# Will this change to a Trainium2 kernel pass its check?

The kernel runs 3 model parts in a row (ditl, mixerb, mamba370) on the 8 cores of one Trainium2 chip. It is written with Tile and Bass and kept as a source tree under src/, which a build step joins into one file. The check builds it, runs it in the instruction-level simulator with the race detector on, and compares the outputs with a reference. The source before the change passes.

## The change

~~~diff
--- a/src/common/memory_map.py
+++ b/src/common/memory_map.py
@@ -76,8 +76,10 @@
     _x = _put(f"x{_i}", [128, 1024], BF16, "boot", "norm1", at=110_208 if _i == 0 else None)
 _put("xh", [128, 4, 1024], BF16, "norm1", "norm1")
 _put("hT", [128, 8, 512], BF16, "norm1", "qkv")
-WORK = _put("qz", [128, 2, 512], BF16, "boot", "attn") - 2048
-_put("kz", [128, 2, 512], BF16, "boot", "attn")
+WORK = _put("qz_b", [128, 2, 256], BF16, "boot", "attn") - 1024
+_put("qz_a", [128, 2, 256], BF16, "boot", "attn")
+for _n in "01":
+    _put("kz_" + _n, [128, 512], BF16, "boot", "attn")
 _put("val", [128, 4, 2, 66], BF16, "boot", "attn")
 for _i in range(2):
     _put(f"probT_{_i}", [128, 4, 256], BF16, "attn", "attn")
--- a/src/ditl/attention.py
+++ b/src/ditl/attention.py
@@ -10,24 +10,26 @@
     sb, pe, act, dve = prog.sb, prog.pe, prog.act, prog.dve
     with prog.section("attention") as sec:
         a = Attention(prog, sec)
-        a.scores(0, 1)
-        v = [qkv.values(prog, sec, j) for j in (0, 1)]
-        a.scores(2, 3)
-        v.append(qkv.values(prog, sec, 2))
+        a.scores(0, 1, 2)
+        v = [qkv.values(prog, sec, 0)]
+        a.scores(3)
         a.rows(0)
-        v.append(qkv.values(prog, sec, 3))
+        v.append(qkv.values(prog, sec, 1))
         a.exponentials(0)
         a.rows(1)
-        rest = mod.rest(prog, sec)
-        a.ready = qkv.copy_values(prog, v[-1])
+        v.append(qkv.values(prog, sec, 2))
+        first = qkv.copy_values(prog, 0, v[1])
         a.exponentials(1)
-        a.scores(4, 5)
-        a.lent = own.turn(prog, sec, a.filled[1])
+        v.append(qkv.values(prog, sec, 3))
+        a.ready = qkv.copy_values(prog, 1, v[3])
+        rest = mod.rest(prog, sec, first)
         a.values(0, rest)
         a.values(1)
         a.scale("b")
+        a.scores(4, 5)
+        a.turn("b")
+        a.lent = own.turn(prog, sec, a.filled[1])
         a.scores(6, 7)
-        a.turn("b")
         for group in (2, 3):
             a.rows(group)
             a.exponentials(group)
@@ -35,22 +37,22 @@
             a.values(group)
         a.scale("a")
         a.turn("a")
-        sec.hold(pe, sb("qz"), sb("kz"), sb("val"), sb("ident"), sb("neg_max"), *prog.both("probT"), *prog.both("mix"))
-        sec.hold(act, sb("qz"), *prog.both("probT"), *prog.banks.pairs)
-        sec.hold(dve, sb("stat2"), sb("neg_max"), *prog.both("mix"), *prog.banks.pairs)
+        sec.hold(pe, sb("qz_b"), sb("qz_a"), *prog.both("kz"), sb("val"), sb("ident"), sb("neg_max"), *prog.both("probT"), *prog.both("mix"))
+        sec.hold(act, sb("qz_b"), sb("qz_a"), *prog.both("probT"), *prog.banks.pairs)
+        sec.hold(dve, sb("stat2"), sb("neg_max"), sb("val"), *prog.both("mix"), *prog.banks.pairs)
 class Attention:
     def __init__(self, prog, sec):
         self.prog, self.sec = prog, sec
         self.max, self.filled, self.exped, self.valued, self.scaled, self.sent = {}, {}, {}, {}, {}, {}
         self.tiles = 0
-    def cols(self, group):
-        return slice(HALF, 2 * HALF) if group < 2 else slice(0, HALF)
+    def queries(self, group):
+        return self.prog.sb("qz_b" if group < 2 else "qz_a")[:, group % 2, :]
     def scores(self, *units):
         prog, nc, sb, pe, dve = self.prog, self.prog.nc, self.prog.sb, self.prog.pe, self.prog.dve
         for u in units:
             (qt, head), out = UNITS[u], prog.banks.f32(S_BANKS[u % 3])
             pe.after(self.max.get(u - 3), self.filled.get((u - 3) // 2), self.lent if u == 6 else None)
-            m = pe.up(nc.tensor.matmul(out, sb("qz")[:, head, qt * 128 : (qt + 1) * 128], sb("kz")[:, head, :], start=True, stop=True))
+            m = pe.up(nc.tensor.matmul(out, self.queries(u // 2)[:, qt % 2 * 128 : (qt % 2 + 1) * 128], sb(f"kz_{head}")[:], start=True, stop=True))
             dve.after(m)
             self.max[u] = dve.up(nc.vector.tensor_reduce(sb("neg_max")[:, u : u + 1], out, X, ALU.max, negate=True))
     def rows(self, group):
@@ -61,7 +63,7 @@
             u = 2 * group + i
             inst = nc.tensor.matmul(bank[at : at + 1, i * 128 : (i + 1) * 128], sb("neg_max")[:, u : u + 1], sb("ident")[:], start=True, stop=True)
         act.after(pe.up(inst))
-        self.filled[group] = act.up(nc.scalar.copy(sb("qz")[at : at + 1, group % 2, self.cols(group)], bank[at : at + 1, 0:HALF]))
+        self.filled[group] = act.up(nc.scalar.copy(self.queries(group)[at : at + 1, :], bank[at : at + 1, 0:HALF]))
     def exponentials(self, group):
         prog, nc, sb, pe, act, head = self.prog, self.prog.nc, self.prog.sb, self.prog.pe, self.prog.act, group % 2
         prob = sb(f"probT_{head}")
@@ -73,7 +75,7 @@
             pe.after(self.exped.get(n - 3))
             for i in range(2):
                 kt = 2 * pair + i
-                inst = nc.tensor.matmul(out[:, i * HALF : (i + 1) * HALF], sb("kz")[:, head, kt * 128 : (kt + 1) * 128], sb("qz")[:, head, self.cols(group)],
+                inst = nc.tensor.matmul(out[:, i * HALF : (i + 1) * HALF], sb(f"kz_{head}")[:, kt * 128 : (kt + 1) * 128], self.queries(group),
                                         start=True, stop=True)
             act.after(pe.up(inst), self.valued.get(group - 2))
             self.exped[n] = act.up(nc.scalar.activation(prob[:, 2 * pair : 2 * pair + 2, :].rearrange("p k q -> p (k q)"), out, ACTF.Exp))
--- a/src/ditl/mod.py
+++ b/src/ditl/mod.py
@@ -2,7 +2,7 @@
 from src.common import idle
 ALU, X = mybir.AluOpType, mybir.AxisListType.X
 BANK, COND_BANK = 6, 4
-REST_BANK = 7
+REST_BANK = 6
 FIRST = {"a": 0, "b": 16}
 def project(prog, sec):
     nc, sb, pe, act = prog.nc, prog.sb, prog.pe, prog.act
@@ -23,8 +23,9 @@
     m = act.up(nc.scalar.copy(mine[:], ps[:, 0 : mine.shape[1]]))
     sec.free(m, mine, prog.banks.pair(BANK // 2))
     idle.table(prog, "exp")
-def rest(prog, sec):
+def rest(prog, sec, free):
     nc, sb = prog.nc, prog.sb
+    prog.pe.after(free)
     w, cond, mine, ps = sb("w_mod_b"), sb("cond"), sb("mod_mine_b"), prog.banks.f32(REST_BANK)
     for g in range(mine.shape[1]):
         inst = nc.tensor.matmul(ps[:, g : g + 1], w[:, g * 128 : (g + 1) * 128], cond[:], start=True, stop=True)
--- a/src/ditl/qkv.py
+++ b/src/ditl/qkv.py
@@ -3,8 +3,8 @@
 from src.ditl.mod import add_up, view
 from src.ditl.config import B_K, B_Q, FT, HALF, QK_SCALE, SCALE1, SHIFT1
 ALU, ACTF = mybir.AluOpType, mybir.ActivationFunctionType
-Q_BANK, K_BANK, V_BANK = 4, 7, 6
-WARM_BANK = 5
+Q_BANK, K_BANK, V_BANKS = 4, 5, (6, 7)
+WARM_BANK = 7
 ON_ACT = (2, 3, 7)
 HEADS = (slice(0, 64), slice(64, 128))
 def project(prog):
@@ -41,40 +41,46 @@
         place(prog, sec, q, k, mq)
 def place(prog, sec, q, k, ready):
     nc, sb, act, dve = prog.nc, prog.sb, prog.act, prog.dve
-    qz, kz, col, eighth = sb("qz"), sb("kz"), sb("col_a"), sb("b_q8")
+    kz, col, eighth = prog.both("kz"), sb("col_a"), sb("b_q8")
     act.after(act.up(nc.scalar.activation(eighth[:], col[:, B_Q : B_Q + 1], ACTF.Copy, scale=QK_SCALE)), ready)
     dve.after(ready)
-    for head, rows in enumerate(HEADS):
-        m_k = act.up(nc.scalar.activation(kz[rows, head, :], k[rows, :], ACTF.Identity, bias=col[rows, B_K : B_K + 1]))
-        m_q = dve.up(nc.vector.tensor_scalar(qz[rows, head, HALF:], q[rows, HALF:], col[rows, B_Q : B_Q + 1], QK_SCALE, ALU.add, ALU.mult))
+    def query(half, head):
+        rows, cols = HEADS[head], slice(HALF, 2 * HALF) if half == "b" else slice(0, HALF)
+        return act.up(nc.scalar.activation(sb("qz_" + half)[rows, head, :], q[rows, cols], ACTF.Identity, bias=eighth[rows, :], scale=QK_SCALE))
+    low, high = HEADS
+    sec.free(act.up(nc.scalar.activation(kz[0][low, :], k[low, :], ACTF.Identity, bias=col[low, B_K : B_K + 1])), kz[0])
+    m_q = dve.up(nc.vector.tensor_scalar(sb("qz_b")[low, 0, :], q[low, HALF:], col[low, B_Q : B_Q + 1], QK_SCALE, ALU.add, ALU.mult))
+    sec.free(m_q, sb("qz_b"))
+    m_k = dve.up(nc.vector.tensor_scalar(kz[1][high, :], k[high, :], col[high, B_K : B_K + 1], None, ALU.add))
+    sec.free(m_k, kz[1])
+    sec.free(query("b", 1), sb("qz_b"))
     act.after(m_q)
-    for head, rows in enumerate(HEADS):
-        m = act.up(nc.scalar.activation(qz[rows, head, 0:HALF], q[rows, 0:HALF], ACTF.Identity, bias=eighth[rows, :], scale=QK_SCALE))
-    sec.free(m_k, kz, prog.banks.pair(K_BANK // 2))
-    sec.free(m_q, qz)
-    sec.free(m, qz, prog.banks.pair(Q_BANK // 2), eighth)
-    for lane, mark in ((act, m), (dve, m_q)):
-        sec.free(mark, sb("mod"), col)
+    query("a", 0)
+    m = query("a", 1)
+    sec.free(m, sb("qz_a"))
+    sec.hold(dve, prog.banks.pair(K_BANK // 2), col, sb("mod"))
+    sec.hold(act, prog.banks.pair(Q_BANK // 2), prog.banks.pair(K_BANK // 2), eighth, sb("mod"), col)
 def values(prog, sec, j):
     nc, sb, pe = prog.nc, prog.sb, prog.pe
-    hT, out = sb("hT"), prog.banks.f32(V_BANK)[:, j * 128 : (j + 1) * 128]
+    hT, out = sb("hT"), prog.banks.f32(V_BANKS[j // 2])[:, j % 2 * 128 : (j % 2 + 1) * 128]
     nc.tensor.matmul(out, sb("ones_row")[0:1, 0:128], sb("b_v")[:], start=True, stop=False)
     for ft in range(FT):
         inst = nc.tensor.matmul(out, hT[:, ft, j * 128 : (j + 1) * 128], sb("w_v")[:, ft, :], start=False, stop=ft == FT - 1)
     m = pe.up(inst)
-    sec.free(m, hT, sb("w_v"), sb("b_v"), sb("ones_row"), prog.banks.pair(V_BANK // 2))
+    sec.free(m, hT, sb("w_v"), sb("b_v"), sb("ones_row"))
     return m
-def copy_values(prog, ready):
-    dst, src = prog.sb("val")[:, :, :, 0:64], prog.banks.f32(V_BANK).rearrange("p (j h e) -> p j h e", j=4, h=2)
+def copy_values(prog, i, ready):
+    dst, src = prog.sb("val")[:, 2 * i : 2 * i + 2, :, 0:64], prog.banks.f32(V_BANKS[i])[:, 0:256].rearrange("p (j h e) -> p j h e", j=2, h=2)
     prog.dve.after(ready)
     return prog.dve.up(prog.nc.vector.tensor_copy(dst, src))
 def frame(prog):
-    nc, pool, qz, kz, val = prog.nc, prog.pool, prog.sb("qz"), prog.sb("kz"), prog.sb("val")
+    nc, sb, pool, kz, val = prog.nc, prog.sb, prog.pool, prog.both("kz"), prog.sb("val")
     with prog.section("frame") as sec:
         for head, rows in enumerate(reversed(HEADS)):
-            nc.gpsimd.memset(qz[rows, head, :], 0.0)
-            pool.after(pool.up(nc.gpsimd.memset(kz[rows, head, :], 0.0)))
-            nc.gpsimd.memset(kz[rows.start : rows.start + 1, head, :], 1.0)
+            for half in "ba":
+                nc.gpsimd.memset(sb("qz_" + half)[rows, head, :], 0.0)
+            pool.after(pool.up(nc.gpsimd.memset(kz[head][rows, :], 0.0)))
+            nc.gpsimd.memset(kz[head][rows.start : rows.start + 1, :], 1.0)
         m = pool.up(nc.gpsimd.memset(val[:, :, :, 64:65], 1.0))
-        sec.free(m, qz, kz, val)
+        sec.free(m, sb("qz_b"), sb("qz_a"), *kz, val)
 
~~~

## Review

The diff moves the K bank from 7 to 5, the V bank from 6 alone to 6 and 7, the warm bank to 7, and splits the qz and kz tiles. This look reads src/ditl/qkv.py, the file of the largest hunk. Which banks does the projection write, under which waits, and what does place free for later sections?

~~~text
$ cat -n src/ditl/qkv.py | sed -n '1,80p'
1	from concourse import mybir
2	from src.common import idle
3	from src.ditl.mod import add_up, view
4	from src.ditl.config import B_K, B_Q, FT, HALF, QK_SCALE, SCALE1, SHIFT1
5	ALU, ACTF = mybir.AluOpType, mybir.ActivationFunctionType
6	Q_BANK, K_BANK, V_BANK = 4, 7, 6
7	WARM_BANK = 5
8	ON_ACT = (2, 3, 7)
9	HEADS = (slice(0, 64), slice(64, 128))
10	def project(prog):
11	    nc, sb, banks = prog.nc, prog.sb, prog.banks
12	    pe, act, dve = prog.pe, prog.act, prog.dve
13	    hT, mod, col = sb("hT"), view(prog), sb("col_a")
14	    with prog.section("qkv") as sec:
15	        ready = add_up(prog, sec, "a")
16	        act.after(ready)
17	        dve.after(ready)
18	        made = []
19	        for ft in range(FT):
20	            src = banks.b16(ft // 2)[:, ft % 2 * 512 : (ft % 2 + 1) * 512]
21	            scale, shift = mod[:, SCALE1, ft : ft + 1], mod[:, SHIFT1, ft : ft + 1]
22	            if ft in ON_ACT:
23	                act.after(made[6] if ft == 7 else None)
24	                made.append(act.up(nc.scalar.activation(hT[:, ft, :], src, ACTF.Identity, bias=shift, scale=scale)))
25	            else:
26	                made.append(dve.up(nc.vector.tensor_scalar(hT[:, ft, :], src, scale, shift, ALU.mult, ALU.add)))
27	        sec.free(made[3], banks.pair(0))
28	        sec.free(made[1], banks.pair(0))
29	        sec.free(made[7], banks.pair(1))
30	        sec.free(made[5], banks.pair(1))
31	        idle.keep_warm(prog, sec, WARM_BANK, 2)
32	        q, k = banks.f32(Q_BANK), banks.f32(K_BANK)
33	        for ft in range(FT):
34	            pe.after(made[ft])
35	            nc.tensor.matmul(k, sb("w_k")[:, ft, :], hT[:, ft, :], start=ft == 0, stop=ft == FT - 1)
36	            inst = nc.tensor.matmul(q, sb("w_q")[:, ft, :], hT[:, ft, :], start=ft == 0, stop=ft == FT - 1)
37	        mq = pe.up(inst)
38	        sec.free(mq, sb("w_q"), sb("w_k"))
39	        for made_last in (made[6], made[7]):
40	            sec.free(made_last, hT)
41	        place(prog, sec, q, k, mq)
42	def place(prog, sec, q, k, ready):
43	    nc, sb, act, dve = prog.nc, prog.sb, prog.act, prog.dve
44	    qz, kz, col, eighth = sb("qz"), sb("kz"), sb("col_a"), sb("b_q8")
45	    act.after(act.up(nc.scalar.activation(eighth[:], col[:, B_Q : B_Q + 1], ACTF.Copy, scale=QK_SCALE)), ready)
46	    dve.after(ready)
47	    for head, rows in enumerate(HEADS):
48	        m_k = act.up(nc.scalar.activation(kz[rows, head, :], k[rows, :], ACTF.Identity, bias=col[rows, B_K : B_K + 1]))
49	        m_q = dve.up(nc.vector.tensor_scalar(qz[rows, head, HALF:], q[rows, HALF:], col[rows, B_Q : B_Q + 1], QK_SCALE, ALU.add, ALU.mult))
50	    act.after(m_q)
51	    for head, rows in enumerate(HEADS):
52	        m = act.up(nc.scalar.activation(qz[rows, head, 0:HALF], q[rows, 0:HALF], ACTF.Identity, bias=eighth[rows, :], scale=QK_SCALE))
53	    sec.free(m_k, kz, prog.banks.pair(K_BANK // 2))
54	    sec.free(m_q, qz)
55	    sec.free(m, qz, prog.banks.pair(Q_BANK // 2), eighth)
56	    for lane, mark in ((act, m), (dve, m_q)):
57	        sec.free(mark, sb("mod"), col)
58	def values(prog, sec, j):
59	    nc, sb, pe = prog.nc, prog.sb, prog.pe
60	    hT, out = sb("hT"), prog.banks.f32(V_BANK)[:, j * 128 : (j + 1) * 128]
61	    nc.tensor.matmul(out, sb("ones_row")[0:1, 0:128], sb("b_v")[:], start=True, stop=False)
62	    for ft in range(FT):
63	        inst = nc.tensor.matmul(out, hT[:, ft, j * 128 : (j + 1) * 128], sb("w_v")[:, ft, :], start=False, stop=ft == FT - 1)
64	    m = pe.up(inst)
65	    sec.free(m, hT, sb("w_v"), sb("b_v"), sb("ones_row"), prog.banks.pair(V_BANK // 2))
66	    return m
67	def copy_values(prog, ready):
68	    dst, src = prog.sb("val")[:, :, :, 0:64], prog.banks.f32(V_BANK).rearrange("p (j h e) -> p j h e", j=4, h=2)
69	    prog.dve.after(ready)
70	    return prog.dve.up(prog.nc.vector.tensor_copy(dst, src))
71	def frame(prog):
72	    nc, pool, qz, kz, val = prog.nc, prog.pool, prog.sb("qz"), prog.sb("kz"), prog.sb("val")
73	    with prog.section("frame") as sec:
74	        for head, rows in enumerate(reversed(HEADS)):
75	            nc.gpsimd.memset(qz[rows, head, :], 0.0)
76	            pool.after(pool.up(nc.gpsimd.memset(kz[rows, head, :], 0.0)))
77	            nc.gpsimd.memset(kz[rows.start : rows.start + 1, head, :], 1.0)
78	        m = pool.up(nc.gpsimd.memset(val[:, :, :, 64:65], 1.0))
79	        sec.free(m, qz, kz, val)
~~~

The projection writes Q in bank 4 and K in bank 7 before the change, with idle.keep_warm on bank 5 ahead of it (lines 31 to 36); line 53 frees K's pair 3, line 55 Q's pair 2, and line 65 pair 3 again after the value products. The diff moves rest, turn and the scores in src/ditl/attention.py. Which score banks and pair banks does this file use, and what waits does each use have?

~~~text
$ cat -n src/ditl/attention.py | sed -n '1,80p'
1	from concourse import mybir
2	from src.ditl import mod, own, qkv
3	from src.ditl.config import HALF, ROW_AT
4	ALU, ACTF = mybir.AluOpType, mybir.ActivationFunctionType
5	X = mybir.AxisListType.X
6	UNITS = [(qt, head) for half in (1, 0) for head in (0, 1) for qt in (2 * half, 2 * half + 1)]
7	S_BANKS, ST_BANKS, O_BANKS = (0, 1, 2), (3, 4, 5), (6, 7)
8	TURN_AT = 256
9	def attend(prog):
10	    sb, pe, act, dve = prog.sb, prog.pe, prog.act, prog.dve
11	    with prog.section("attention") as sec:
12	        a = Attention(prog, sec)
13	        a.scores(0, 1)
14	        v = [qkv.values(prog, sec, j) for j in (0, 1)]
15	        a.scores(2, 3)
16	        v.append(qkv.values(prog, sec, 2))
17	        a.rows(0)
18	        v.append(qkv.values(prog, sec, 3))
19	        a.exponentials(0)
20	        a.rows(1)
21	        rest = mod.rest(prog, sec)
22	        a.ready = qkv.copy_values(prog, v[-1])
23	        a.exponentials(1)
24	        a.scores(4, 5)
25	        a.lent = own.turn(prog, sec, a.filled[1])
26	        a.values(0, rest)
27	        a.values(1)
28	        a.scale("b")
29	        a.scores(6, 7)
30	        a.turn("b")
31	        for group in (2, 3):
32	            a.rows(group)
33	            a.exponentials(group)
34	        for group in (2, 3):
35	            a.values(group)
36	        a.scale("a")
37	        a.turn("a")
38	        sec.hold(pe, sb("qz"), sb("kz"), sb("val"), sb("ident"), sb("neg_max"), *prog.both("probT"), *prog.both("mix"))
39	        sec.hold(act, sb("qz"), *prog.both("probT"), *prog.banks.pairs)
40	        sec.hold(dve, sb("stat2"), sb("neg_max"), *prog.both("mix"), *prog.banks.pairs)
41	class Attention:
42	    def __init__(self, prog, sec):
43	        self.prog, self.sec = prog, sec
44	        self.max, self.filled, self.exped, self.valued, self.scaled, self.sent = {}, {}, {}, {}, {}, {}
45	        self.tiles = 0
46	    def cols(self, group):
47	        return slice(HALF, 2 * HALF) if group < 2 else slice(0, HALF)
48	    def scores(self, *units):
49	        prog, nc, sb, pe, dve = self.prog, self.prog.nc, self.prog.sb, self.prog.pe, self.prog.dve
50	        for u in units:
51	            (qt, head), out = UNITS[u], prog.banks.f32(S_BANKS[u % 3])
52	            pe.after(self.max.get(u - 3), self.filled.get((u - 3) // 2), self.lent if u == 6 else None)
53	            m = pe.up(nc.tensor.matmul(out, sb("qz")[:, head, qt * 128 : (qt + 1) * 128], sb("kz")[:, head, :], start=True, stop=True))
54	            dve.after(m)
55	            self.max[u] = dve.up(nc.vector.tensor_reduce(sb("neg_max")[:, u : u + 1], out, X, ALU.max, negate=True))
56	    def rows(self, group):
57	        prog, nc, sb, pe, act = self.prog, self.prog.nc, self.prog.sb, self.prog.pe, self.prog.act
58	        at, bank = ROW_AT[group % 2], prog.banks.f32(S_BANKS[(2 * group + 1) % 3])
59	        pe.after(self.max[2 * group + 1])
60	        for i in range(2):
61	            u = 2 * group + i
62	            inst = nc.tensor.matmul(bank[at : at + 1, i * 128 : (i + 1) * 128], sb("neg_max")[:, u : u + 1], sb("ident")[:], start=True, stop=True)
63	        act.after(pe.up(inst))
64	        self.filled[group] = act.up(nc.scalar.copy(sb("qz")[at : at + 1, group % 2, self.cols(group)], bank[at : at + 1, 0:HALF]))
65	    def exponentials(self, group):
66	        prog, nc, sb, pe, act, head = self.prog, self.prog.nc, self.prog.sb, self.prog.pe, self.prog.act, group % 2
67	        prob = sb(f"probT_{head}")
68	        pe.after(self.filled[group])
69	        for pair in range(2):
70	            n = self.tiles
71	            self.tiles += 1
72	            out = prog.banks.f32(ST_BANKS[n % 3])
73	            pe.after(self.exped.get(n - 3))
74	            for i in range(2):
75	                kt = 2 * pair + i
76	                inst = nc.tensor.matmul(out[:, i * HALF : (i + 1) * HALF], sb("kz")[:, head, kt * 128 : (kt + 1) * 128], sb("qz")[:, head, self.cols(group)],
77	                                        start=True, stop=True)
78	            act.after(pe.up(inst), self.valued.get(group - 2))
79	            self.exped[n] = act.up(nc.scalar.activation(prob[:, 2 * pair : 2 * pair + 2, :].rearrange("p k q -> p (k q)"), out, ACTF.Exp))
80	    def values(self, group, *free):
~~~

Lines 31 and 53 to 57 of src/ditl/qkv.py name prog.banks, banks.pair, sec.free and idle.keep_warm, whose definitions are not shown there. Where in src/ are the banks, the free and hold calls, and the helper both defined, and who else touches banks.f32, b16 or pair?

~~~text
$ grep -rnE 'def (free|hold|section|after|up|both|sb|pair|f32|b16|keep_warm|table|turn)\b|BANK|banks\.(f32|b16|pair|pairs)' src
src/ditl/norm1.py:7:WARM_BANK, COLUMN_BANK = 4, 7
src/ditl/norm1.py:8:BANKS = range(4)
src/ditl/norm1.py:25:        idle.keep_warm(prog, sec, WARM_BANK, 6)
src/ditl/norm1.py:31:                inst = nc.tensor.transpose(prog.banks.b16(ft // 2)[:, c : c + 128], xh[:, j, ft * 128 : (ft + 1) * 128], sb("ident")[:])
src/ditl/norm1.py:33:                idle.keep_warm(prog, sec, WARM_BANK, 3)
src/ditl/norm1.py:35:                consts.turn_columns(prog, sec, "a", COLUMN_BANK)
src/ditl/norm1.py:38:        sec.free(pe.up(inst), xh, sb("ident"), prog.banks.pair(0), prog.banks.pair(1))
src/ditl/proj.py:9:BANKS = {"b": (0, 1), "a": (4, 5)}
src/ditl/proj.py:10:SUM_BANK, SQUARE_BANK, WARM_BANK = 2, 3, 6
src/ditl/proj.py:16:        idle.keep_warm(prog, sec, WARM_BANK, 1)
src/ditl/proj.py:17:        centered = center(prog, sec, sb("h2_b"), sb("x1h_b"), SUM_BANK, rounded)
src/ditl/proj.py:20:        rooted = deviation(prog, sec, sb("root_b"), range(FT), EPS, SQUARE_BANK, squared)
src/ditl/proj.py:25:        centered = center(prog, sec, sb("h2_a"), sb("x1h_a"), SUM_BANK, rounded)
src/ditl/proj.py:28:        idle.keep_warm(prog, sec, WARM_BANK, 2)
src/ditl/proj.py:29:        deviation(prog, sec, sb("root_a"), range(FT), EPS, SQUARE_BANK, squared, rooted)
src/ditl/proj.py:30:        idle.keep_warm(prog, sec, WARM_BANK, 6)
src/ditl/proj.py:37:        out = prog.banks.f32(BANKS[half][i // 4])[:, i % 4 * OWN : (i % 4 + 1) * OWN]
src/ditl/proj.py:41:        out = prog.banks.f32(BANKS[half][b])
src/ditl/proj.py:56:        att = prog.banks.f32(BANKS[half][b])[:, 0:128].rearrange("p (f t) -> p f t", f=4)
src/ditl/proj.py:60:    sec.free(rounded, prog.banks.pair(BANKS[half][0] // 2))
src/ditl/mod.py:4:BANK, COND_BANK = 6, 4
src/ditl/mod.py:5:REST_BANK = 7
src/ditl/mod.py:9:    w, cond, mine, ps = sb("w_mod_a"), sb("cond"), sb("mod_mine_a"), prog.banks.f32(BANK)
src/ditl/mod.py:11:    row, col = sb("cond_in"), prog.banks.f32(COND_BANK)[:, 0:1]
src/ditl/mod.py:16:    sec.free(m, prog.banks.pair(COND_BANK // 2))
src/ditl/mod.py:24:    sec.free(m, mine, prog.banks.pair(BANK // 2))
src/ditl/mod.py:28:    w, cond, mine, ps = sb("w_mod_b"), sb("cond"), sb("mod_mine_b"), prog.banks.f32(REST_BANK)
src/ditl/fold.py:5:BANK = 7
src/ditl/fold.py:20:    w, out, shift = sb("w_up"), prog.banks.f32(BANK)[:, 0:4], sb("shift2")
src/ditl/fold.py:28:    sec.free(m, sb("b_up"), sb("col_a"), prog.banks.pair(BANK // 2))
src/ditl/own.py:5:BANK = 0
src/ditl/own.py:6:def turn(prog, sec, free):
src/ditl/own.py:8:    xo, xoT, bank = sb("xo"), sb("xoT"), prog.banks.b16(BANK)
src/ditl/finish.py:8:BANK, ROW_BANKS = 5, (3, 4)
src/ditl/finish.py:12:    out = prog.banks.f32(BANK)[:, 0 : FT * OWN]
src/ditl/finish.py:18:        sec.free(m, prog.banks.pair(BANK // 2))
src/ditl/finish.py:26:        turn_rows(prog, sec, parts, rows, ROW_BANKS, (prog.act, prog.act if half == "b" else prog.dve))
src/ditl/attention.py:7:S_BANKS, ST_BANKS, O_BANKS = (0, 1, 2), (3, 4, 5), (6, 7)
src/ditl/attention.py:39:        sec.hold(act, sb("qz"), *prog.both("probT"), *prog.banks.pairs)
src/ditl/attention.py:40:        sec.hold(dve, sb("stat2"), sb("neg_max"), *prog.both("mix"), *prog.banks.pairs)
(170 lines in all)
~~~

The grep over src/ printed part of the list: norm1 writes banks 0 to 3 with COLUMN_BANK 7, own.turn uses bank 0, and mod.project uses banks 6 and 4. Lines 50 to 79 of src/ditl/attention.py wait per unit, group or tile; values, scale and turn were not reached. Do self.values, with rest and self.ready, and the reordered scale and turn wait correctly on O_BANKS 6 and 7?

~~~text
$ cat -n src/ditl/attention.py | sed -n '80,130p'
80	    def values(self, group, *free):
81	        prog, nc, sb, pe, head = self.prog, self.prog.nc, self.prog.sb, self.prog.pe, group % 2
82	        prob = sb(f"probT_{head}")
83	        pe.after(self.exped[2 * group + 1], self.ready, *free)
84	        for i in range(2):
85	            pe.after(self.sent.get(i) if group == 2 else None)
86	            out = prog.banks.f32(O_BANKS[i])[:, head * 66 : head * 66 + 65]
87	            for kt in range(4):
88	                inst = nc.tensor.matmul(out, prob[:, kt, i * 128 : (i + 1) * 128], sb("val")[:, kt, head, 0:65], start=kt == 0, stop=kt == 3)
89	        self.valued[group] = pe.up(inst)
90	    def scale(self, half):
91	        prog, nc, sb, dve = self.prog, self.prog.nc, self.prog.sb, self.prog.dve
92	        dve.after(self.valued[1 if half == "b" else 3])
93	        for i in range(2):
94	            out = prog.banks.f32(O_BANKS[i])[:, 0:132].rearrange("p (h e) -> p h e", h=2)
95	            inv = sb("stat2")[:, 2 * i : 2 * i + 2]
96	            dve.after(dve.up(nc.vector.reciprocal(inv, out[:, :, 64])))
97	            self.scaled[i] = dve.up(nc.vector.tensor_tensor(sb(f"mix_{i}")[:].rearrange("p (h e) -> p h e", h=2), out[:, :, 0:64],
98	                                                            inv.unsqueeze(2).to_broadcast([128, 2, 64]), ALU.mult))
99	    def turn(self, half):
100	        prog, nc, sb, pe, dve = self.prog, self.prog.nc, self.prog.sb, self.prog.pe, self.prog.dve
101	        dest = sb("mixT_" + half)
102	        for i in range(2):
103	            out = prog.banks.b16(O_BANKS[i])[:, 2 * TURN_AT : 2 * TURN_AT + 128]
104	            pe.after(self.scaled[i])
105	            dve.after(pe.up(nc.tensor.transpose(out, sb(f"mix_{i}")[:], sb("ident")[:])))
106	            self.sent[i] = dve.up(nc.vector.tensor_copy(dest[:, 4 * i : 4 * i + 4, :].rearrange("p r t -> p (r t)"), out))
107	        self.sec.free(self.sent[1], dest)
~~~

Lines 83 to 88 of src/ditl/attention.py make PE wait on the last exp, self.ready and the rest mark before writing banks 6 and 7, and lines 92 and 104 order scale and turn by marks. The rest mark and prog.banks.pair come from elsewhere. How does prog.banks, in src/common/banks.py, lay out pairs and banks?

~~~text
$ cat -n src/common/banks.py | sed -n '1,50p'
1	from concourse import mybir
2	F32, BF16 = mybir.dt.float32, mybir.dt.bfloat16
3	WORDS = 512
4	class Banks:
5	    def __init__(self, nc):
6	        self.pairs = [nc.alloc_psum_tensor(f"pair{i}", [128, 2 * WORDS], F32) for i in range(4)]
7	    def pair(self, i):
8	        return self.pairs[i]
9	    def f32(self, bank):
10	        return self.pairs[bank // 2][:, bank % 2 * WORDS : (bank % 2 + 1) * WORDS]
11	    def b16(self, bank):
12	        return self.f32(bank).bitcast(BF16)
13	    def wide(self, i, cols):
14	        return self.pairs[i][:].rearrange("p (b c) -> p b c", b=2)[:, :, :cols]
~~~

The diff moves REST_BANK in src/ditl/mod.py from 7 to 6 and adds a wait on first, the mark of the first value copy. Who copies the rest result out of bank 6, which mark does rest return, and what does mod.project leave in bank pair 3?

~~~text
$ cat -n src/ditl/mod.py | sed -n '1,60p'
1	from concourse import mybir
2	from src.common import idle
3	ALU, X = mybir.AluOpType, mybir.AxisListType.X
4	BANK, COND_BANK = 6, 4
5	REST_BANK = 7
6	FIRST = {"a": 0, "b": 16}
7	def project(prog, sec):
8	    nc, sb, pe, act = prog.nc, prog.sb, prog.pe, prog.act
9	    w, cond, mine, ps = sb("w_mod_a"), sb("cond"), sb("mod_mine_a"), prog.banks.f32(BANK)
10	    idle.table(prog, "silu")
11	    row, col = sb("cond_in"), prog.banks.f32(COND_BANK)[:, 0:1]
12	    m = pe.up(nc.tensor.matmul(col, row[:], sb("ones_row")[0:1, 0:1], start=True, stop=True))
13	    sec.free(m, row, sb("ones_row"))
14	    act.after(m)
15	    m = act.up(nc.scalar.activation(cond[:], col, mybir.ActivationFunctionType.Silu))
16	    sec.free(m, prog.banks.pair(COND_BANK // 2))
17	    pe.after(m)
18	    for g in range(mine.shape[1]):
19	        inst = nc.tensor.matmul(ps[:, g : g + 1], w[:, g * 128 : (g + 1) * 128], cond[:], start=True, stop=True)
20	    m = pe.up(inst)
21	    sec.free(m, w, cond)
22	    act.after(m)
23	    m = act.up(nc.scalar.copy(mine[:], ps[:, 0 : mine.shape[1]]))
24	    sec.free(m, mine, prog.banks.pair(BANK // 2))
25	    idle.table(prog, "exp")
26	def rest(prog, sec):
27	    nc, sb = prog.nc, prog.sb
28	    w, cond, mine, ps = sb("w_mod_b"), sb("cond"), sb("mod_mine_b"), prog.banks.f32(REST_BANK)
29	    for g in range(mine.shape[1]):
30	        inst = nc.tensor.matmul(ps[:, g : g + 1], w[:, g * 128 : (g + 1) * 128], cond[:], start=True, stop=True)
31	    m = prog.pe.up(inst)
32	    sec.free(m, w, cond)
33	    prog.act.after(m)
34	    m = prog.act.up(nc.scalar.copy(mine[:], ps[:, 0 : mine.shape[1]]))
35	    sec.free(m, mine)
36	    return m
37	def add_up(prog, sec, part):
38	    nc, sb, dve = prog.nc, prog.sb, prog.dve
39	    every, first = sb("mod_all_" + part), FIRST[part]
40	    out = sb("mod")[:, first : first + every.shape[2]]
41	    dve.after(dve.up(nc.vector.tensor_reduce(out, every[:].rearrange("p r g -> p g r"), X, ALU.add)))
42	    m = dve.up(nc.vector.tensor_tensor(out, out, sb("col_m")[:, first : first + every.shape[2]], ALU.add))
43	    sec.free(m, every, sb("col_m"), sb("mod"))
44	    return m
45	def first(prog):
46	    with prog.section("mod_a") as sec:
47	        project(prog, sec)
48	def add_rest(prog):
49	    with prog.section("mod_sum") as sec:
50	        add_up(prog, sec, "b")
51	def add_ones(prog):
52	    nc, col, pool = prog.nc, prog.sb("col_m"), prog.pool
53	    with prog.section("mod_ones") as sec:
54	        for c in (1, 4):
55	            m = pool.up(nc.gpsimd.tensor_scalar(col[:, 8 * c : 8 * c + 8], col[:, 8 * c : 8 * c + 8], 1.0, None, ALU.add))
56	        sec.free(m, col)
57	def view(prog):
58	    return prog.sb("mod")[:].rearrange("p (c t) -> p c t", c=6)
~~~

Banks are halves of four pair tensors; rest returns the ACT copy mark, which values(0) awaits. What section, free and hold do, and what keep_warm does, decides whether K in bank 5 and warming in bank 7 are ordered after norm1. In which files do they and the put table stand?

~~~text
$ grep -rnE 'def (free|hold|section|after|up|both|sb|keep_warm|_put|turn_columns|__enter__|__exit__)\b|^class |sb\("(val|xoT?|mix)|"(qz|kz)' src
src/ditl/proj.py:31:        sec.hold(pe, sb("w_o"), sb("mix_all_b"), sb("mix_all_a"), sb("b_o_row"), sb("ones_row"))
src/ditl/proj.py:32:        sec.hold(dve, sb("mod"), sb("xoT"))
src/ditl/proj.py:34:    nc, pe, w, mix = prog.nc, prog.pe, prog.sb("w_o"), prog.sb("mix_all_" + half)
src/ditl/proj.py:59:        rounded = dve.up(nc.vector.tensor_tensor(x1h[:, tiles, :], x1[:, tiles, :], sb("xoT")[:, tiles, own_of(half)], ALU.add))
src/ditl/proj.py:64:    sec.free(dve.up(prog.nc.vector.tensor_tensor(x1[:], x1[:], prog.sb("xoT")[:, :, own_of(half)], ALU.add)), x1)
src/ditl/plan.py:15:        prog.exchange.scatter("mix_" + half, prog.sb("mixT_" + half))
src/ditl/own.py:8:    xo, xoT, bank = sb("xo"), sb("xoT"), prog.banks.b16(BANK)
src/ditl/attention.py:38:        sec.hold(pe, sb("qz"), sb("kz"), sb("val"), sb("ident"), sb("neg_max"), *prog.both("probT"), *prog.both("mix"))
src/ditl/attention.py:39:        sec.hold(act, sb("qz"), *prog.both("probT"), *prog.banks.pairs)
src/ditl/attention.py:41:class Attention:
src/ditl/attention.py:53:            m = pe.up(nc.tensor.matmul(out, sb("qz")[:, head, qt * 128 : (qt + 1) * 128], sb("kz")[:, head, :], start=True, stop=True))
src/ditl/attention.py:64:        self.filled[group] = act.up(nc.scalar.copy(sb("qz")[at : at + 1, group % 2, self.cols(group)], bank[at : at + 1, 0:HALF]))
src/ditl/attention.py:76:                inst = nc.tensor.matmul(out[:, i * HALF : (i + 1) * HALF], sb("kz")[:, head, kt * 128 : (kt + 1) * 128], sb("qz")[:, head, self.cols(group)],
src/ditl/attention.py:88:                inst = nc.tensor.matmul(out, prob[:, kt, i * 128 : (i + 1) * 128], sb("val")[:, kt, head, 0:65], start=kt == 0, stop=kt == 3)
src/ditl/attention.py:101:        dest = sb("mixT_" + half)
src/ditl/ffn.py:8:def both(prog, half):
src/ditl/ffn.py:11:def up(prog, half):
src/ditl/loads.py:29:    own = [(sb("xo")[32 * i : 32 * i + 32, :], ins["ditl_x"][bass.ds(pid * 32 + 256 * i, 32), :]) for i in range(2)]
src/ditl/loads.py:30:    return [(sb("xo"), own)]
src/ditl/qkv.py:44:    qz, kz, col, eighth = sb("qz"), sb("kz"), sb("col_a"), sb("b_q8")
src/ditl/qkv.py:68:    dst, src = prog.sb("val")[:, :, :, 0:64], prog.banks.f32(V_BANK).rearrange("p (j h e) -> p j h e", j=4, h=2)
src/ditl/qkv.py:72:    nc, pool, qz, kz, val = prog.nc, prog.pool, prog.sb("qz"), prog.sb("kz"), prog.sb("val")
src/mixerb/channel_mix.py:11:    def up(m):
src/common/idle.py:4:def keep_warm(prog, sec, bank, n):
src/common/arena.py:16:class Arena:
src/common/banks.py:4:class Banks:
src/common/stream.py:2:class Queue:
src/common/stream.py:8:class Stream:
src/common/lanes.py:2:class Lane:
src/common/lanes.py:6:    def up(self, inst):
src/common/lanes.py:10:    def after(self, *marks):
src/common/lanes.py:14:class Section:
src/common/lanes.py:17:    def __enter__(self):
src/common/lanes.py:23:    def free(self, mark, *tensors):
src/common/lanes.py:25:    def hold(self, lane, *tensors):
src/common/lanes.py:29:    def __exit__(self, kind, value, trace):
src/common/memory_map.py:12:def _put(name, shape, dtype, born, dies, at=None):
src/common/memory_map.py:79:WORK = _put("qz", [128, 2, 512], BF16, "boot", "attn") - 2048
src/common/memory_map.py:80:_put("kz", [128, 2, 512], BF16, "boot", "attn")
src/common/consts.py:35:def turn_columns(prog, sec, name, bank):
(46 lines in all)
~~~

The grep places Lane and Section in src/common/lanes.py from line 2, keep_warm in src/common/idle.py line 4, and the tile table in src/common/memory_map.py. Section.free takes a mark and tensors, and hold a lane. Does a later section wait on every freed mark of a tensor, or on the last write of a tensor only?

~~~text
$ cat -n src/common/lanes.py | sed -n '1,50p'
1	ENGINES = ("pe", "act", "dve", "pool")
2	class Lane:
3	    def __init__(self, tc, name, engine):
4	        self.name, self.eng, self.n = name, engine, 0
5	        self.sem = tc.alloc_semaphore("lane_" + name)
6	    def up(self, inst):
7	        inst.then_inc(self.sem, 1)
8	        self.n += 1
9	        return (self, self.n)
10	    def after(self, *marks):
11	        for m in marks:
12	            if m is not None:
13	                self.eng.wait_ge(m[0].sem, m[1])
14	class Section:
15	    def __init__(self, prog, name):
16	        self.prog, self.name, self.done, self.held = prog, name, {}, []
17	    def __enter__(self):
18	        for lane in self.prog.lanes:
19	            lane.n = 0
20	        self.guard = self.prog.tc.tile_critical(name=self.name, done=self.done)
21	        self.guard.__enter__()
22	        return self
23	    def free(self, mark, *tensors):
24	        self.done.setdefault((mark[0].sem, mark[1]), []).extend(t[:] for t in tensors)
25	    def hold(self, lane, *tensors):
26	        self.held.append((lane, tensors))
27	    def loaded(self, sem, count, *tensors):
28	        self.done.setdefault((sem, count), []).extend(t[:] for t in tensors)
29	    def __exit__(self, kind, value, trace):
30	        if kind is None:
31	            for lane, tensors in [h for h in self.held if h[0].n]:
32	                self.free((lane, lane.n), *tensors)
33	            for lane in self.prog.lanes:
34	                if lane.n:
35	                    self.done.setdefault((lane.sem, lane.n), [])
36	        return self.guard.__exit__(kind, value, trace)
37	def make_lanes(tc):
38	    nc = tc.nc
39	    return [Lane(tc, n, e) for n, e in zip(ENGINES, (nc.tensor, nc.scalar, nc.vector, nc.gpsimd))]
~~~

Lines 23 to 35 of src/common/lanes.py hand marks to tile_critical; they do not show what a later section awaits, so that stays open. The diff puts value products 1, 2 and 3 after rows(0) and 2 and 3 after exponentials(0), which writes probT_0. In src/common/memory_map.py, do hT, w_v or b_v share bytes with probT, mix or neg_max, and does the split keep offsets?

~~~text
$ cat -n src/common/memory_map.py | sed -n '1,80p'
1	from concourse import mybir
2	ORDER = (
3	    "boot", "mod", "norm1", "qkv", "attn", "proj", "ffn", "fin",
4	    "tok0", "chan0", "sum0", "tok1", "chan1", "sum1",
5	    "min", "mixing", "mout", "msum", "end",
6	)
7	PHASE = {name: i for i, name in enumerate(ORDER)}
8	F32, BF16 = mybir.dt.float32, mybir.dt.bfloat16
9	SLAB = 212_000
10	BUFFERS = {}
11	_at = {"next": 0}
12	def _put(name, shape, dtype, born, dies, at=None):
13	    size = 4 if dtype == F32 else 2
14	    for d in shape[1:]:
15	        size *= d
16	    off = _at["next"] if at is None else at
17	    BUFFERS[name] = (off, shape, dtype, PHASE[born], PHASE[dies])
18	    _at["next"] = off + size + -size % 32
19	    return _at["next"]
20	_put("ident", [128, 128], BF16, "boot", "end", at=0)
21	_put("zeros", [128, 512], BF16, "boot", "end")
22	_put("steps", [128, 256], BF16, "boot", "end")
23	_put("mask", [128, 128], BF16, "boot", "end")
24	_put("ones", [128, 128], BF16, "boot", "end")
25	_put("td_own", [128, 2, 3, 32], BF16, "boot", "sum1")
26	_put("b_td_own", [1, 2, 32], BF16, "boot", "sum1")
27	_put("b_v", [1, 128], BF16, "boot", "qkv")
28	_put("one", [1, 1], F32, "boot", "end")
29	_put("rms_mine", [128, 32], F32, "sum1", "min")
30	_put("rate", [128, 4], F32, "sum1", "mixing")
31	_put("ones_row", [1, 512], BF16, "boot", "end")
32	_put("vec_a", [14, 128], BF16, "boot", "attn")
33	_put("vec_m", [48, 128], BF16, "boot", "mod")
34	_put("vec_b", [74, 128], BF16, "boot", "attn")
35	_put("col_a", [128, 14], F32, "boot", "end")
36	_put("col_m", [128, 48], F32, "boot", "qkv")
37	_put("col_b", [128, 74], F32, "boot", "end")
38	_put("eps", [128, 2], F32, "boot", "end")
39	_put("power", [128, 2], F32, "boot", "end")
40	_put("heads", [128, 12], BF16, "boot", "end")
41	_put("cond_in", [1, 128], BF16, "boot", "mod")
42	_put("cond", [128, 1], BF16, "mod", "mod")
43	_put("mod_mine_a", [128, 16], F32, "mod", "mod")
44	_put("mod_mine_b", [128, 32], F32, "mod", "mod")
45	_put("mod", [128, 48], F32, "norm1", "end")
46	_put("stat1", [128, 4, 20], F32, "norm1", "norm1")
47	_put("gated", [128, 8], F32, "norm1", "end")
48	_put("shift2", [128, 8], BF16, "proj", "proj")
49	_put("b_up", [128, 4], F32, "proj", "ffn")
50	_put("cen", [128, 8, 32], F32, "proj", "end")
51	_put("sq", [128, 8, 32], BF16, "proj", "end")
52	_put("root_b", [128, 32], F32, "proj", "end")
53	_put("root_a", [128, 32], F32, "proj", "end")
54	_put("stat2", [128, 4], F32, "attn", "attn")
55	_put("neg_max", [128, 8], BF16, "attn", "attn")
56	_put("b_q8", [128, 1], F32, "qkv", "qkv")
57	_put("w_mod_a", [128, 2048], BF16, "boot", "mod", at=11_776)
58	_put("w_mod_b", [128, 4096], BF16, "boot", "mod")
59	_put("w_q", [128, 8, 128], BF16, "boot", "qkv")
60	_put("w_k", [128, 8, 128], BF16, "boot", "qkv")
61	_put("w_v", [128, 8, 128], BF16, "boot", "qkv")
62	_put("w_o", [128, 8, 1024], BF16, "boot", "proj")
63	_put("w_up", [128, 8, 512], BF16, "boot", "ffn")
64	for _n in "01":
65	    _put("w_dn_" + _n, [128, 2, 1024], BF16, "boot", "sum0")
66	for _i in range(2):
67	    _put(f"g_t{_i}", [128, 768], BF16, "boot", "sum1")
68	    _put(f"b_t{_i}", [128, 768], BF16, "boot", "sum1")
69	    _put(f"tu{_i}", [128, 2, 384], BF16, "boot", "sum1")
70	    _put(f"td{_i}", [128, 3, 256], BF16, "boot", "sum1")
71	    _put(f"cu{_i}", [128, 6, 384], BF16, "boot", "sum1")
72	    _put(f"cd{_i}", [128, 3, 768], BF16, "boot", "sum1")
73	_put("w_in", [128, 8, 772], BF16, "boot", "min")
74	_put("w_om", [128, 2, 1024], BF16, "boot", "mout")
75	for _i in range(4):
76	    _x = _put(f"x{_i}", [128, 1024], BF16, "boot", "norm1", at=110_208 if _i == 0 else None)
77	_put("xh", [128, 4, 1024], BF16, "norm1", "norm1")
78	_put("hT", [128, 8, 512], BF16, "norm1", "qkv")
79	WORK = _put("qz", [128, 2, 512], BF16, "boot", "attn") - 2048
80	_put("kz", [128, 2, 512], BF16, "boot", "attn")
~~~

From x0 at 110208, four x tiles of 2048, xh of 8192 and hT of 8192 put qz_b at 134784; the four split tiles take 4096 bytes, as before, and WORK stays 134784. probT follows val there, off hT. Which later tiles with explicit offsets, born during attention, overlap hT at 126592 to 134784, w_v, qz, kz or val?

~~~text
$ cat -n src/common/memory_map.py | sed -n '81,150p'
81	_put("val", [128, 4, 2, 66], BF16, "boot", "attn")
82	for _i in range(2):
83	    _put(f"probT_{_i}", [128, 4, 256], BF16, "attn", "attn")
84	for _i in range(2):
85	    _put(f"mix_{_i}", [128, 128], BF16, "attn", "attn")
86	_at["next"] = WORK + 11_776
87	_put("xo", [64, 1024], BF16, "boot", "norm1")
88	_put("xoT", [128, 8, 64], F32, "norm1", "proj")
89	for _h in "ba":
90	    _put("mixT_" + _h, [128, 8, 32], BF16, "attn", "proj")
91	    _put("x1_" + _h, [128, 8, 32], F32, "proj", "sum1")
92	    _put("x1h_" + _h, [128, 8, 32], BF16, "proj", "proj")
93	    _put("h2_" + _h, [128, 8, 32], BF16, "proj", "ffn")
94	    _put("y0_" + _h, [128, 8, 32], BF16, "fin", "min")
95	_put("diag", [128, 18, 128], BF16, "boot", "mixing")
96	_put("ub", [128, 4, 260], BF16, "boot", "min")
97	for _h in "ba":
98	    _put("hid_" + _h, [128, 4, 256], BF16, "ffn", "sum0", at=_x - 8192 if _h == "b" else None)
99	    for _n in "01":
100	        _put(f"part_{_h}_{_n}", [128, 8, 4, 32], BF16, "ffn", "tok1")
101	_put("rows_t", [1, 4, 768], BF16, "proj", "sum0", at=WORK)
102	_put("w_up2", [128, 8, 512], BF16, "proj", "ffn", at=BUFFERS["hT"][0])
103	_put("pre", [128, 4, 256], F32, "ffn", "ffn", at=BUFFERS["w_q"][0])
104	_put("y0_rows_b", [128, 2, 1024], BF16, "fin", "tok1", at=BUFFERS["hT"][0])
105	_put("y0_rows_a", [128, 2, 1024], BF16, "fin", "end")
106	_put("ht", [128, 2, 768], BF16, "tok0", "tok1", at=BUFFERS["w_mod_a"][0])
107	_put("u", [128, 3, 768], BF16, "tok0", "sum1")
108	_put("tu_root", [128, 2, 384], BF16, "tok0", "tok1")
109	_put("x1b", [128, 6, 2, 132], BF16, "chan0", "chan1")
110	_put("hidm", [128, 3, 256], BF16, "chan0", "chan1")
111	_put("pre_m", [128, 3, 256], F32, "chan0", "chan1")
112	_put("mean_diag", [128, 2, 128], BF16, "chan0", "chan1")
113	_put("junk", [128, 2, 128], BF16, "chan0", "chan1")
114	_put("wsum", [128, 384], BF16, "fin", "chan1")
115	_put("stat4", [128, 6], F32, "chan0", "chan1")
116	_put("root16", [128, 2], BF16, "chan0", "chan1")
117	_put("b_ch", [128, 3], F32, "fin", "chan1")
118	_put("b_c16", [128, 6], BF16, "fin", "chan1")
119	_at["next"] = WORK + 6144
120	for _i in range(2):
121	    for _n, _f in (("0", 4), ("1", 2)):
122	        _put(f"partm{_i}_{_n}", [128, 8, _f, 32], BF16, f"chan{_i}", f"sum{_i}")
123	_put("x2_own", [128, 6, 32], BF16, "sum0", "sum1")
124	_put("y1", [128, 6, 32], BF16, "sum1", "end")
125	_put("y1_rows", [128, 2, 768], BF16, "min", "end", at=WORK + 3072)
126	_put("stat3", [128, 2, 20], F32, "tok0", "chan1", at=BUFFERS["stat1"][0])
127	_put("uc", [128, 4, 256], BF16, "min", "mixing", at=BUFFERS["w_o"][0])
128	_put("gu", [128, 2, 256], F32, "min", "min")
129	_put("sg", [128, 2, 256], BF16, "min", "mixing")
130	for _n in ("dt_pre", "dt_low", "dt", "neg_run"):
131	    _put(_n, [128, 2, 4], F32, "min", "mixing")
132	_put("a", [128, 2, 4], BF16, "min", "mixing")
133	_put("fade", [128, 4, 384], BF16, "min", "mixing")
134	_put("lf", [128, 4, 384], BF16, "mixing", "mixing")
135	_put("vdt", [128, 2, 256], BF16, "mixing", "mixing")
136	for _n in ("m2", "sqm"):
137	    _put(_n, [128, 2, 256], BF16, "mixing", "mout")
138	for _n, _f in (("0", 5), ("1", 4)):
139	    _put(f"partu_{_n}", [128, 8, _f, 32], BF16, "mout", "msum")
140	_put("rst2", [128, 32], F32, "msum", "msum")
141	_put("tmp2", [128, 8, 32], F32, "msum", "msum")
142	for _n in "01":
143	    _put("y2_" + _n, [128, 4, 32], BF16, "msum", "end")
144	for _n in "01":
145	    _put("y2_row_" + _n, [32, 512], BF16, "msum", "end")
146	_put("mod_all_a", [128, 8, 16], F32, "boot", "end", at=164_864)
147	_put("mod_all_b", [128, 8, 32], F32, "boot", "end")
148	for _h in "ba":
149	    _put("mix_all_" + _h, [128, 8, 32], BF16, "boot", "end")
150	    _put("h2_all_" + _h, [128, 8, 8, 32], BF16, "boot", "sum1")
~~~

Lines 81 to 150 answer the overlap question: w_up2 and y0_rows_b start at hT but are born in proj and fin, and probT and mix start past val. The new place no longer frees pair 3, which the qkv section now touches through WARM_BANK 7. Does keep_warm in src/common/idle.py free the pair that it writes?

~~~text
$ cat -n src/common/idle.py | sed -n '1,30p'
1	SETS = {"silu": "silu_and_others", "exp": "natural_log_exp_and_others", "gelu": "gelu_apprx_tanh_and_others"}
2	def table(prog, name):
3	    prog.nc.scalar.preload_act_table_set(SETS[name])
4	def keep_warm(prog, sec, bank, n):
5	    for _ in range(n):
6	        inst = prog.nc.tensor.matmul(prog.banks.f32(bank), prog.sb("zeros")[:, 0:128], prog.sb("zeros")[:], start=True, stop=True)
7	    sec.free(prog.pe.up(inst), prog.sb("zeros"), prog.banks.pair(bank // 2))
~~~

Line 7 of src/common/idle.py frees the written pair with a PE mark, so pair 3 is declared after warming. Still open is what tile_critical, called at line 20 of src/common/lanes.py, does with done at section entry and exit. Which tensors does it require to be declared, and who waits on several marks for one tensor?

~~~text
$ grep -rnE '\bdone\b|def tile_critical|critical.*(wait|sem|barrier)' lib/concourse
(library or docs, not printed)
~~~

The grep placed tile_critical at line 849 of lib/concourse/tile_rust.pyi with its done argument, but did not show which tensors must be declared or who waits on several marks, so the entry rule stays open. The marks, offsets and orders inside the sections that were read show no lost wait. Does the changed kernel pass the check?

## Verdict

1. The change splits qz and kz, moves K to bank 5, warming to 7, V to banks 6 and 7, rest to 6, and reorders attention.
2. Memory: memory_map.py:75-80 puts qz_b at 134784; four tiles of 1024 bytes replace two of 2048, so val and WORK stay. Late value products still read hT, but probT lies past val, and w_up2 (line 102) is born in proj.
3. Banks 6 and 7: each V half fills columns 0:256; turn uses 256 upward. The first copy reads bank 6 after v[1]; rest waits for that copy; values(0) waits for a.ready and rest's ACT mark (attention.py:83, mod.py:34-36).
4. Scores: unit 3 waits for max[0]; rows(1) waits for max[3]; own.turn gets filled[1]; unit 6 waits for lent. Rows(0) uses bank 1, scores(3) bank 0. No cycle of waits was found; own.py's body was not read.
5. Declarations: idle.py:7 frees pair 3 after warming. New holds free pair 2 at the last ACT and DVE marks (lanes.py:31-32). Each kz tile is freed by its writer; qz_b by both, qz_a by ACT. Attention holds all pairs on ACT and DVE, and val on DVE as well.
6. The heaviest risk, a section entered before K and Q are placed or bank 5 is read, depends on tile_critical's entry waits, which were not read; it stays open, but pair 2 and the split tiles are declared, so it likely holds.

Forecast: passes.

## The check

~~~text
tile_stack_ditl_mixerb_mamba370.py: 49 modules, 1914 lines
Relative error of output 0 in the simulator: 2.399e-03
Relative error of output 1 in the simulator: 4.913e-03
Relative error of output 2 in the simulator: 6.450e-03
1 passed
~~~

## What the pass rests on

The check passed, with the largest relative error 6.450e-03; a pass does not show why. The bank choice in the diff puts rest in bank 6, which the first value copy reads, and the new wait in rest is what separates them. Does the check fail when this wait alone is removed from src/ditl/mod.py?

The new prog.pe.after(free) in rest makes PE wait for the DVE mark of the first value copy, which reads columns 0:256 of bank 6. Rest then writes up to 32 columns of the same bank from column 0. The waits ahead of rest on PE are for max[3] and earlier, for filled and for exped, all ahead of or apart from the copy on DVE. Without the wait nothing orders the DVE read before the PE write, so the race detector should report a data race.

~~~diff
--- a/src/ditl/mod.py
+++ b/src/ditl/mod.py
@@ -25,7 +25,6 @@
     idle.table(prog, "exp")
 def rest(prog, sec, free):
     nc, sb = prog.nc, prog.sb
-    prog.pe.after(free)
     w, cond, mine, ps = sb("w_mod_b"), sb("cond"), sb("mod_mine_b"), prog.banks.f32(REST_BANK)
     for g in range(mine.shape[1]):
         inst = nc.tensor.matmul(ps[:, g : g + 1], w[:, g * 128 : (g + 1) * 128], cond[:], start=True, stop=True)
~~~

Data race: the race detector likely reports RaceCondition on pair3, between a PE matmul of rest in src/ditl/mod.py and the DVE tensor_copy of copy_values in src/ditl/qkv.py. The build likely succeeds.

~~~text
tile_stack_ditl_mixerb_mamba370.py: 49 modules, 1913 lines
E   concourse.bass_interp.WorkerRaceCondition: Worker process crashed during simulation: 1 (exit code 1), 2 (exit code 1), 3 (exit code 1), 4 (exit code 1), 5 (exit code 1), 6 (exit code 1), 7 (exit code 1), 8 (exit code 1)
E   Worker 1 raised bass_rust.PsumBankConflict: PSUM bank conflict (core 0): PE WRITE(pair3) and the earlier DVE READ(pair3) both use PSUM bank 6, partitions 0-31, and nothing orders them: the earlier instruction is DVE instruction #30 and engine PE is only synchronized with DVE instructions through #29. Two engines may not access one 2048-byte PSUM bank within the same 32-partition quadrant at the same time, reads included and whether or not their bytes overlap (here partitions 0-127 on DVE and 0-127 on PE): the bank is one single-ported RAM per partition and the hardware does not arbitrate. On trn2 the NEFF runs to completion and NRT reports TRAINIUM_NC_ERROR_TYPE_PSUM_COLLISION (NRT_EXEC_COMPLETED_WITH_ERR, code 1004), a colliding read can return corrupted data and a colliding Activation or DVE write is mostly dropped; measured for every pairing of a PE write, an Activation read or write and a DVE read or write in one block, clean across quadrants and across banks. Order the two with a semaphore wait, or put them on different banks. (neuron-cc's scheduler fences such pairs, in a p
E   Prior Instruction I-651 : DVE TensorCopy wait:S[lane_pe]>=8 out=[dt.bfloat16@timed_kernel/val_164_set:[[528, 128], [66, 4], [1, 64]]] in=[dt.float32@pair3_set:[[1024, 128], [1, 256]]]  update:S[lane_dve]++1 layer=timed_kernel
E   Current Instruction I-673 :  PE Matmult wait:S[stream_sp3]>=80 out=[dt.float32@pair3_set:[[1024, 128], [1, 1]]] in=[dt.bfloat16@timed_kernel/cond_116_set:[[1, 128], [1, 1]], dt.bfloat16@timed_kernel/w_mod_b_132_set:[[4096, 128], [1, 128]]] start_tensor_calc=True stop_tensor_calc=True tile_size=(128, 128) tile_position=(0, 0)  layer=timed_kernel
E   Prior READ AP: PhysicalAccessPattern(ap=[[1024, 128], [1, 256]], offset=0, dtype=dt.float32, dynamic_ap_info=None, memref='pair3', memsetref='pair3_set', shape_register=None, bass_ap=None)
E   Current WRITE AP: PhysicalAccessPattern(ap=[[1024, 128], [1, 1]], offset=0, dtype=dt.float32, dynamic_ap_info=None, memref='pair3', memsetref='pair3_set', shape_register=None, bass_ap=None)
E   Prior Instruction Traceback:
E     File "test_sim_stack_ditl_mixerb_mamba370.py", line 1161, in test_tile_stack_ditl_mixerb_mamba370
E       _rtest()
E     File "test_sim_stack_ditl_mixerb_mamba370.py", line 867, in test_tile_stack_ditl_mixerb_mamba370
E       _ret = tile_stack_ditl_mixerb_mamba370_kernel(tc, ins, outs)
E     File "src/main.py:8, in tile_stack_ditl_mixerb_mamba370_kernel
E       schedule__run(tc, ins, outs)
E     File "src/schedule.py:27, in schedule__run
E       ditl_plan__attend(prog)
E     File "src/ditl/plan.py:12, in ditl_plan__attend
E       ditl_attention__attend(prog)
E     File "src/ditl/attention.py:21, in ditl_attention__attend
E       first = ditl_qkv__copy_values(prog, 0, v[1])
E     File "src/ditl/qkv.py:75, in ditl_qkv__copy_values
E       return prog.dve.up(prog.nc.vector.tensor_copy(dst, src))
E   Current Instruction Traceback:
E     File "test_sim_stack_ditl_mixerb_mamba370.py", line 1161, in test_tile_stack_ditl_mixerb_mamba370
E       _rtest()
E     File "test_sim_stack_ditl_mixerb_mamba370.py", line 867, in test_tile_stack_ditl_mixerb_mamba370
E       _ret = tile_stack_ditl_mixerb_mamba370_kernel(tc, ins, outs)
E     File "src/main.py:8, in tile_stack_ditl_mixerb_mamba370_kernel
E       schedule__run(tc, ins, outs)
E     File "src/schedule.py:27, in schedule__run
E       ditl_plan__attend(prog)
E     File "src/ditl/plan.py:12, in ditl_plan__attend
E       ditl_attention__attend(prog)
E     File "src/ditl/attention.py:25, in ditl_attention__attend
E       rest = ditl_mod__rest(prog, sec, first)
E     File "src/ditl/mod.py:30, in ditl_mod__rest
E       inst = nc.tensor.matmul(ps[:, g : g + 1], w[:, g * 128 : (g + 1) * 128], cond[:], start=True, stop=True)
E   (The other workers' errors are in this exception's `raised`, and on stderr.)
1 failed
~~~

## Why

The changed kernel passed with mod.rest writing bank 6 of pair3, from which the first qkv.copy_values reads on DVE. In src/ditl/mod.py, prog.pe.after(free) makes PE wait on lane_dve for that copy's mark. With that line alone removed, the kernel was built, but worker 1 raised PsumBankConflict in the simulator: at rest's matmul PE was synchronized with DVE instructions only through #29, and the copy was #30. That bears out that the changed order rests on this wait. The runs do not isolate the other edits, such as the tile split, the new holds and the reordered scores.

In these versions, rest and the first value copy passed on separate banks without a wait for that copy, and on one bank with it; on one bank without it, the check failed.

Read before the verdict: src/ditl/qkv.py:1-80, src/ditl/attention.py:1-80, src/ditl/attention.py:80-130, src/common/banks.py:1-50, src/ditl/mod.py:1-60, src/common/lanes.py:1-50, src/common/memory_map.py:1-80, src/common/memory_map.py:81-150, src/common/idle.py:1-30.
